# Will this change to a Trainium2 kernel pass its check?

The kernel runs 3 model parts in a row (tinyllama, hgrn, minicpm2) on the 8 cores of one Trainium2 chip. It is written with Tile and Bass and kept as a source tree under src/, which a build step joins into one file. The check builds it, runs it in the instruction-level simulator with the race detector on, and compares the outputs with a reference. The source before the change passes.

## The change

~~~diff
--- a/src/common/consts.py
+++ b/src/common/consts.py
@@ -1,5 +1,6 @@
 from src.common.types import ALU, BF16, F32, P
 from src.common.arena import Buf
+from src.common.stream import Load
 MASKED = -1.0e30
 PLAN = [
     Buf("ident", (P, P), BF16, "start", "end"),
@@ -34,17 +35,20 @@
 class Vectors:
     def __init__(self, kit):
         self.kit, self.rows, self.cols, self.used, self.at = kit, kit.take("vec_rows"), kit.take("vecs"), 0, {}
+        self.moves = []
         kit.nc.vector.memset(self.rows[:], 0.0)
     def add(self, name, src, n, width=P):
         self.at[name] = self.used
-        self.kit.stream.small(self.rows[self.used : self.used + n, 0:width], src.rearrange("(n w) -> n w", w=width))
+        self.moves.append((self.rows[self.used : self.used + n, 0:width], src.rearrange("(n w) -> n w", w=width)))
         self.used += n
     def add_copies(self, name, src, copies):
         self.at[name] = self.used
         w = src.shape[-1]
         for i in range(copies):
-            self.kit.stream.small(self.rows[self.used : self.used + 1, i * w : (i + 1) * w], src[:, :])
+            self.moves.append((self.rows[self.used : self.used + 1, i * w : (i + 1) * w], src[:, :]))
         self.used += 1
+    def loads(self):
+        return [Load(self.rows, tuple(self.moves))]
     def finish(self):
         ps = self.kit.bank("tr", [P, P], dtype=BF16)
         self.kit.nc.tensor.transpose(ps[:], self.rows[:], self.kit.consts.ident[:])
--- a/src/common/glu.py
+++ b/src/common/glu.py
@@ -28,7 +28,7 @@
             now = self.halves(i, ps)
             late and late()
             late = now
-        late()
+        return late()
     def tile(self, i):
         nc, lo, t = self.kit.nc, self.tiles[i], self.hid.shape[-1]
         if i == 0:
@@ -45,9 +45,10 @@
         nc.vector.tensor_mul(both[:], ps[:], self.factors.out[:].unsqueeze(1).to_broadcast([P, 2, t]))
         nc.scalar.activation(act[:], both[:, 0, :], ACT.Silu)
         def join():
-            nc.vector.tensor_mul(self.hid[:, i, :], act[:], both[:, 1, :])
+            made = nc.vector.tensor_mul(self.hid[:, i, :], act[:], both[:, 1, :])
             if self.box is not None and i % 2:
                 self.kit.line.gather(self.box[:, :, i - 1 : i + 1, :], self.hid[:, i - 1 : i + 1, :])
+            return made
         return join
 def parts(kit, name, hid, w_down, part):
     tiles = range(hid.shape[1])
--- a/src/common/rope.py
+++ b/src/common/rope.py
@@ -1,8 +1,7 @@
+from src.common.stream import Load
 from src.common.types import BF16, P
-def load_table(kit, name, src):
-    tok = kit.take(name)
-    kit.stream.small(tok[:, :, 0, :], src.rearrange("(j p) e -> p j e", p=P))
-    return tok
+def table_load(tok, src):
+    return Load(tok, ((tok[:, :, 0, :], src.rearrange("(j p) e -> p j e", p=P)),))
 def tables(kit, tok, out):
     nc = kit.nc
     tiles = tok.shape[1]
--- a/src/common/stream.py
+++ b/src/common/stream.py
@@ -19,8 +19,6 @@
                     self.nc.sync.dma_start(out=out, in_=src).then_inc(sem, 16)
             if after is not None:
                 self.tc.add_manual_dep(section, after.ins.name, SYNC, reason="leave the DMA engines to the exchange")
-    def small(self, out, src):
-        self.nc.sync.dma_start(out=out, in_=src)
 def strips(out, src, count):
     n = src.shape[-1] // count
     cut = [slice(i * n, (i + 1) * n) for i in range(count)]
--- a/src/minicpm2/plan.py
+++ b/src/minicpm2/plan.py
@@ -19,8 +19,7 @@
     Buf("m_spread", (B, HEADS), BF16, "start", "m_attend"),
     Buf("m_qb", (P, (PAIRS + 1) * HEADS), BF16, "h_ffn", "m_attend"),
     Buf("m_sq", (P, KT, B), BF16, "m_qkv", "m_ffn"),
-    Buf("m_xg", (P, KT, B), F32, "m_qkv", "m_qkv"),
-    Buf("m_h", (P, KT, B), BF16, "m_qkv", "m_qkv"),
+    Buf("m_xg", (P, KT, B), BF16, "m_qkv", "m_qkv"),
     Buf("m_rstd_col", (B, 1), F32, "m_qkv", "m_qkv"),
     Buf("m_rstd", (P, B), F32, "m_qkv", "m_qkv"),
     Buf("m_raw", (P, G + 1, B), BF16, "m_qkv", "m_qkv"),
--- a/src/minicpm2/qkv.py
+++ b/src/minicpm2/qkv.py
@@ -27,24 +27,21 @@
     nc = kit.nc
     x, w = kit.kept["m_x"], kit.kept.pop("m_w_qkv")
     rot = kit.kept["m_mats"][0]
-    sq, xg, h, rstd = (kit.take(f"m_{name}") for name in ("sq", "xg", "h", "rstd"))
+    sq, xg, rstd, col = (kit.take(f"m_{name}") for name in ("sq", "xg", "rstd", "rstd_col"))
+    nc.vector.tensor_mul(xg[:], x, kit.vectors.cols_of("m_g_a", KT).unsqueeze(2).to_broadcast([P, KT, B]))
     nc.scalar.activation(sq[:], x, ACT.Square)
-    ps = kit.bank("acc", [B, 1])
-    first = accumulate(nc, ps[:], [(sq[:, k, :], kit.consts.ones_col[:]) for k in range(KT)])
-    nc.vector.tensor_mul(xg[:], x, kit.vectors.cols_of("m_g_a", KT).unsqueeze(2).to_broadcast([P, KT, B]))
-    col = kit.take("m_rstd_col")
-    norms.finish(kit, col[:], ps[:], 1.0 / D)
-    norms.spread(kit, col[:], rstd[:])
-    nc.vector.tensor_mul(h[:], xg[:], rstd[:].unsqueeze(1).to_broadcast([P, KT, B]))
-    raw, turned = kit.take("m_raw"), kit.bank("acc", [P, G + 1, B])
+    sums = kit.bank("tr", [B, 1])
+    first = accumulate(nc, sums[:], [(sq[:, k, :], kit.consts.ones_col[:]) for k in range(KT)])
+    norms.finish(kit, col[:], sums[:], 1.0 / D)
     ps = kit.bank("acc", [P, G + 1, B])
     for g in range(G + 1):
-        accumulate(nc, ps[:, g, :], [(w[:, k, g * P : (g + 1) * P], h[:, k, :]) for k in range(KT)])
-    nc.scalar.mul(raw[:, 0:G, :], ps[:, 0:G, :], SCALE)
-    nc.vector.tensor_copy(raw[:, G, :], ps[:, G, :])
+        accumulate(nc, ps[:, g, :], [(w[:, k, g * P : (g + 1) * P], xg[:, k, :]) for k in range(KT)])
+    norms.spread(kit, col[:], rstd[:])
+    raw, turned = kit.take("m_raw"), kit.bank("acc", [P, G + 1, B])
+    nc.vector.tensor_mul(raw[:], ps[:], rstd[:].unsqueeze(1).to_broadcast([P, G + 1, B]))
     nc.tensor.matmul(turned[:], rot[:], raw[:], start=True, stop=True)
     place(kit, turned)
-    values(kit, h, w)
+    values(kit, xg, w, col)
     return first
 def place(kit, turned):
     nc, qb, kT = kit.nc, kit.kept["m_qb"], kit.kept["m_kT"]
@@ -52,14 +49,14 @@
     for half in range(2):
         part = slice(E * half, E * half + E)
         src = turned[part].rearrange("p g (i d) -> p d i g", d=2)[:, half]
-        nc.vector.tensor_copy(slots[part, :, G * half : G * half + G], src[:, :, 0:G])
+        nc.vector.tensor_scalar_mul(slots[part, :, G * half : G * half + G], src[:, :, 0:G], SCALE)
         nc.vector.tensor_copy(kT[part, :, PAST], src[:, :, G])
-def values(kit, h, w):
+def values(kit, xg, w, col):
     nc = kit.nc
     v_new, v_rep = kit.take("m_v_new"), kit.take("m_v_rep")
     ps = kit.bank("acc", [B, E])
-    accumulate(nc, ps[:], [(h[:, k, :], w[:, k, Q + K :]) for k in range(KT)])
-    nc.scalar.copy(v_new[:], ps[:].unsqueeze(1).to_broadcast([B, 2, E]))
+    accumulate(nc, ps[:], [(xg[:, k, :], w[:, k, Q + K :]) for k in range(KT)])
+    nc.scalar.mul(v_new[:], ps[:].unsqueeze(1).to_broadcast([B, 2, E]), col[:])
     rep = kit.bank("acc", [v_rep.shape[0], P])
     nc.tensor.matmul(rep[:], kit.kept["m_mats"][2][:], v_new[:], start=True, stop=True)
     nc.scalar.copy(v_rep[:], rep[:])
--- a/src/schedule.py
+++ b/src/schedule.py
@@ -44,18 +44,20 @@
     push = kit.stream.push
     push(t_embed.loads(kit))
     kit.start()
-    t_embed.small_loads(kit)
-    push(t_qkv.loads(kit))
+    push(t_embed.small_loads(kit) + t_qkv.loads(kit))
     kit.find_core()
     push(t_oproj.loads(kit))
+def vectors(kit):
+    t_vectors.add(kit)
+    h_vectors.add(kit)
+    m_setup.vectors(kit)
+    return kit.vectors.loads()
 def first_layer(kit):
     push = kit.stream.push
     t_qkv.double_key(kit)
     t_embed.run(kit)
     t_qkv.run(kit)
-    for layer in (t_vectors.add, h_vectors.add, m_setup.vectors):
-        layer(kit)
-    push(t_ffn.loads(kit))
+    push(vectors(kit) + t_ffn.loads(kit))
     t_attention.start(kit)
     t_attention.scores(kit, 0)
     t_attention.scores(kit, 1)
@@ -68,7 +70,6 @@
     kit.vectors.finish()
     h_project.biases(kit)
     m_setup.matrices(kit)
-    kit.warm(4)
     for c in range(COUNT):
         t_oproj.run(kit, c)
     kit.warm(4)
@@ -83,24 +84,22 @@
     steps.run(wave[:2])
     push(m_cache.key_loads(kit))
     steps.run(wave[2:3])
-    h_enter.fold_gain(kit, behind=t_ffn.close(kit, 0))
+    t_ffn.close(kit, 0)
     h_enter.send(kit, 0)
     push(m_qkv.loads(kit))
-    steps.run(wave[3:])
+    steps.run(wave[3:-1])
+    h_enter.fold_gain(kit, behind=wave[-1]())
     push(h_ffn.down_loads(kit))
     h_enter.send_sums(kit, 0)
     t_ffn.down(kit, 1)
     steps.run(h_project.steps(kit, 0))
-    kit.warm(2)
     h_oproj.send(kit, 0, after=outputs.store_gathered(kit, 0, kit.kept["h_in"][0][0], kit.outs[0]))
     t_ffn.close(kit, 1)
     h_enter.send(kit, 1)
     m_cache.turn_keys(kit, Evac(kit.nc), range(0, 2))
     h_enter.send_sums(kit, 1)
     m_cache.turn_keys(kit, Evac(kit.nc), range(2, 6))
-    kit.warm(2)
     h_oproj.run(kit, 0)
-    kit.warm(2)
     steps.run(h_project.steps(kit, 1))
     h_oproj.send(kit, 1, after=outputs.store_gathered(kit, 1, kit.kept["h_in"][1][0], kit.outs[0]))
     push(m_cache.value_loads(kit), after=kit.kept["h_arrived"])
@@ -109,23 +108,23 @@
     m_setup.blanks(kit)
     m_qkv.double(kit)
     m_cache.turn_keys(kit, Evac(kit.nc), range(6, 12))
-    kit.warm(3)
     down = h_ffn.down(kit, 0)
     steps.run(down.steps())
     steps.run(h_ffn.gate_up(kit, 1).steps())
     kit.warm(3)
-    steps.run(h_ffn.down(kit, 1).steps())
+    down = h_ffn.down(kit, 1)
+    steps.run(down.steps())
+    push(m_oproj.loads(kit) + m_ffn.loads(kit) + m_ffn.down_loads(kit), after=down.arrived[1])
 def third_layer(kit):
     m_qkv.enter(kit)
     done = Outputs(kit)
     toks = [done.turn(c, kit.kept["h_y"][c]) for c in range(COUNT)]
     mark = m_qkv.run(kit)
-    kit.stream.push(m_oproj.loads(kit) + m_ffn.loads(kit) + m_ffn.down_loads(kit), after=mark)
+    for c in range(COUNT):
+        done.store(c, toks[c], kit.outs[1], after=mark)
     m_attention.scores(kit)
     m_attention.mix(kit)
-    mark = m_oproj.run(kit)
-    for c in range(COUNT):
-        done.store(c, toks[c], kit.outs[1], after=mark)
+    m_oproj.run(kit)
     m_ffn.run(kit)
     m_close.run(kit)
 
--- a/src/tinyllama/embed.py
+++ b/src/tinyllama/embed.py
@@ -8,8 +8,9 @@
     return [whole(x[j], kit.ins["tinyllama_x"][j * P : (j + 1) * P, :]) for j in range(TILES)]
 def small_loads(kit):
     gain = kit.kept["t_gain_raw"] = kit.take("t_gain_raw")
-    kit.stream.small(gain[:], kit.ins["tinyllama_g_a"].rearrange("(p k) -> p k", k=KT))
-    kit.kept["t_tables"] = [rope.load_table(kit, f"t_{name}_tok", kit.ins[f"tinyllama_{name}"]) for name in ("cos", "sin")]
+    kit.kept["t_tables"] = toks = [kit.take(f"t_{name}_tok") for name in ("cos", "sin")]
+    tables = [rope.table_load(tok, kit.ins[f"tinyllama_{name}"]) for tok, name in zip(toks, ("cos", "sin"))]
+    return [whole(gain, kit.ins["tinyllama_g_a"].rearrange("(p k) -> p k", k=KT)), *tables]
 def run(kit):
     nc = kit.nc
     x, hT, fac, gain = kit.kept.pop("t_x"), kit.take("t_hT"), kit.take("t_fac"), kit.take("t_gain")
~~~

## Review

The change moves small loads into the stream queue, reorders the m_qkv norm, and moves several pushes. First question: in src/schedule.py, what order do the loads, the vectors, the warms and the phases take before the change?

~~~text
$ cat -n src/schedule.py | sed -n '1,80p'
1	from src.common import boxes, consts, outputs, steps, warm, workspace
2	from src.common.arena import Arena
3	from src.common.banks import Banks
4	from src.common.chunks import COUNT
5	from src.common.evac import Evac
6	from src.common.exchange import Line
7	from src.common.kit import Kit
8	from src.common.outputs import Outputs
9	from src.common.stream import Stream
10	from src.common.types import PE, POOL
11	from src.hgrn import enter as h_enter
12	from src.hgrn import ffn as h_ffn
13	from src.hgrn import oproj as h_oproj
14	from src.hgrn import plan as h_plan
15	from src.hgrn import project as h_project
16	from src.hgrn import vectors as h_vectors
17	from src.minicpm2 import attention as m_attention
18	from src.minicpm2 import cache as m_cache
19	from src.minicpm2 import close as m_close
20	from src.minicpm2 import ffn as m_ffn
21	from src.minicpm2 import oproj as m_oproj
22	from src.minicpm2 import plan as m_plan
23	from src.minicpm2 import qkv as m_qkv
24	from src.minicpm2 import setup as m_setup
25	from src.tinyllama import attention as t_attention
26	from src.tinyllama import embed as t_embed
27	from src.tinyllama import ffn as t_ffn
28	from src.tinyllama import oproj as t_oproj
29	from src.tinyllama import plan as t_plan
30	from src.tinyllama import qkv as t_qkv
31	from src.tinyllama import vectors as t_vectors
32	def run(tc, ins, outs):
33	    plan = [*consts.PLAN, *workspace.PLAN, *boxes.PLAN, *outputs.PLAN, *warm.PLAN, *t_plan.PLAN, *h_plan.PLAN, *m_plan.PLAN]
34	    with tc.sbuf_pool(name="arena", bufs=1) as sbuf, tc.psum_pool(name="banks", bufs=1) as psum:
35	        arena = Arena(sbuf, plan)
36	        mail = boxes.Boxes(arena)
37	        kit = Kit(tc, tc.nc, ins, outs, arena, Banks(psum), Stream(tc), mail, Line(tc, mail.all()))
38	        with tc.manual_schedule(engines={PE, POOL}):
39	            first_loads(kit)
40	            first_layer(kit)
41	            second_layer(kit)
42	            third_layer(kit)
43	def first_loads(kit):
44	    push = kit.stream.push
45	    push(t_embed.loads(kit))
46	    kit.start()
47	    t_embed.small_loads(kit)
48	    push(t_qkv.loads(kit))
49	    kit.find_core()
50	    push(t_oproj.loads(kit))
51	def first_layer(kit):
52	    push = kit.stream.push
53	    t_qkv.double_key(kit)
54	    t_embed.run(kit)
55	    t_qkv.run(kit)
56	    for layer in (t_vectors.add, h_vectors.add, m_setup.vectors):
57	        layer(kit)
58	    push(t_ffn.loads(kit))
59	    t_attention.start(kit)
60	    t_attention.scores(kit, 0)
61	    t_attention.scores(kit, 1)
62	    t_attention.mix(kit, 0)
63	    t_attention.scores(kit, 2)
64	    t_attention.mix(kit, 1)
65	    t_oproj.send(kit, 0)
66	    t_attention.mix(kit, 2)
67	    t_oproj.send(kit, 1)
68	    kit.vectors.finish()
69	    h_project.biases(kit)
70	    m_setup.matrices(kit)
71	    kit.warm(4)
72	    for c in range(COUNT):
73	        t_oproj.run(kit, c)
74	    kit.warm(4)
75	    wave = t_ffn.gate_up(kit, 0).wave_steps(4)
76	    mark = wave[0]()
77	    push(t_ffn.down_loads(kit) + h_project.loads(kit) + h_oproj.loads(kit) + h_ffn.loads(kit), after=mark)
78	    steps.run(wave[1:])
79	    t_ffn.down(kit, 0)
80	def second_layer(kit):
~~~

The diff removes m_h, narrows m_xg to BF16 and moves a sum to bank tr. Next: how does src/minicpm2/qkv.py use these tiles and banks before the change, from its start on?

~~~text
$ cat -n src/minicpm2/qkv.py | sed -n '1,70p'
1	from src.common import norms
2	from src.common.chunks import COUNT, WIDTH
3	from src.common.matmul import accumulate
4	from src.common.stream import Load
5	from src.common.types import ACT, P
6	from src.common.weights import rows
7	from src.minicpm2.config import B, D, E, G, KT, OWNERS, PAIRS, PAST, SCALE
8	Q, K = G * 2 * E, 2 * E
9	def loads(kit):
10	    kit.kept["m_w_once"] = once = kit.take("m_w_once")
11	    q, k, v = (rows(kit.ins[f"minicpm2_w_{name}"]) for name in "qkv")
12	    n = G * E
13	    return [Load(once, ((once[:, :, 0:n], q), (once[:, :, n : n + E], k), (once[:, :, n + E :], v)))]
14	def double(kit):
15	    once, w = kit.kept.pop("m_w_once"), kit.take("m_w_qkv")
16	    heads = once[:, :, 0 : (G + 1) * E].rearrange("p k (g e) -> p k g e", e=E)
17	    twice = w[:, :, 0 : Q + K].rearrange("p k (g d e) -> p k g d e", g=G + 1, d=2)
18	    for d in range(2):
19	        kit.nc.gpsimd.tensor_copy(twice[:, :, :, d, :], heads)
20	    kit.nc.gpsimd.tensor_copy(w[:, :, Q + K :], once[:, :, (G + 1) * E :])
21	    kit.kept["m_w_qkv"] = w
22	def enter(kit):
23	    x = kit.boxes.next(COUNT - 1, B)
24	    kit.line.gather(x, kit.kept["h_y"][COUNT - 1][:, :, WIDTH - B : WIDTH])
25	    kit.kept["m_x"] = x[:, 0:OWNERS].rearrange("p r j t -> p (r j) t")
26	def run(kit):
27	    nc = kit.nc
28	    x, w = kit.kept["m_x"], kit.kept.pop("m_w_qkv")
29	    rot = kit.kept["m_mats"][0]
30	    sq, xg, h, rstd = (kit.take(f"m_{name}") for name in ("sq", "xg", "h", "rstd"))
31	    nc.scalar.activation(sq[:], x, ACT.Square)
32	    ps = kit.bank("acc", [B, 1])
33	    first = accumulate(nc, ps[:], [(sq[:, k, :], kit.consts.ones_col[:]) for k in range(KT)])
34	    nc.vector.tensor_mul(xg[:], x, kit.vectors.cols_of("m_g_a", KT).unsqueeze(2).to_broadcast([P, KT, B]))
35	    col = kit.take("m_rstd_col")
36	    norms.finish(kit, col[:], ps[:], 1.0 / D)
37	    norms.spread(kit, col[:], rstd[:])
38	    nc.vector.tensor_mul(h[:], xg[:], rstd[:].unsqueeze(1).to_broadcast([P, KT, B]))
39	    raw, turned = kit.take("m_raw"), kit.bank("acc", [P, G + 1, B])
40	    ps = kit.bank("acc", [P, G + 1, B])
41	    for g in range(G + 1):
42	        accumulate(nc, ps[:, g, :], [(w[:, k, g * P : (g + 1) * P], h[:, k, :]) for k in range(KT)])
43	    nc.scalar.mul(raw[:, 0:G, :], ps[:, 0:G, :], SCALE)
44	    nc.vector.tensor_copy(raw[:, G, :], ps[:, G, :])
45	    nc.tensor.matmul(turned[:], rot[:], raw[:], start=True, stop=True)
46	    place(kit, turned)
47	    values(kit, h, w)
48	    return first
49	def place(kit, turned):
50	    nc, qb, kT = kit.nc, kit.kept["m_qb"], kit.kept["m_kT"]
51	    slots = qb[:].rearrange("p (i s) -> p i s", s=2 * G * (PAIRS + 1))
52	    for half in range(2):
53	        part = slice(E * half, E * half + E)
54	        src = turned[part].rearrange("p g (i d) -> p d i g", d=2)[:, half]
55	        nc.vector.tensor_copy(slots[part, :, G * half : G * half + G], src[:, :, 0:G])
56	        nc.vector.tensor_copy(kT[part, :, PAST], src[:, :, G])
57	def values(kit, h, w):
58	    nc = kit.nc
59	    v_new, v_rep = kit.take("m_v_new"), kit.take("m_v_rep")
60	    ps = kit.bank("acc", [B, E])
61	    accumulate(nc, ps[:], [(h[:, k, :], w[:, k, Q + K :]) for k in range(KT)])
62	    nc.scalar.copy(v_new[:], ps[:].unsqueeze(1).to_broadcast([B, 2, E]))
63	    rep = kit.bank("acc", [v_rep.shape[0], P])
64	    nc.tensor.matmul(rep[:], kit.kept["m_mats"][2][:], v_new[:], start=True, stop=True)
65	    nc.scalar.copy(v_rep[:], rep[:])
66	    kit.kept["m_v_rep"] = v_rep
~~~

The tile plans are given to an Arena in src/schedule.py line 35. Next: how does src/common/arena.py place a Buf by its start and end phases, and does it assert on the phase in which a tile is taken?

~~~text
$ cat -n src/common/arena.py | sed -n '1,80p'
1	from dataclasses import dataclass
2	from concourse import mybir
3	from src.common.chunks import COUNT
4	from src.common.epochs import INDEX
5	ALIGN = 64
6	LIMIT = 207 * 1024
7	SMALL = 1024
8	@dataclass(frozen=True)
9	class Buf:
10	    name: str
11	    shape: tuple
12	    dtype: object
13	    born: str
14	    dies: str
15	    @property
16	    def bytes(self):
17	        n = mybir.dt.size(self.dtype)
18	        for extent in self.shape[1:]:
19	            n *= extent
20	        return -(-n // ALIGN) * ALIGN
21	    def meets(self, other):
22	        return INDEX[self.born] <= INDEX[other.dies] and INDEX[other.born] <= INDEX[self.dies]
23	def each(name, shape, dtype, born, dies):
24	    return [Buf(f"{name}{c}", shape, dtype, born, dies) for c in range(COUNT)]
25	def fit(order):
26	    at, top, placed = {}, 0, []
27	    for b in order:
28	        spot = 0
29	        for lo, hi in sorted((at[p.name], at[p.name] + p.bytes) for p in placed if p.meets(b)):
30	            if spot + b.bytes <= lo:
31	                break
32	            spot = max(spot, hi)
33	        at[b.name] = spot
34	        top = max(top, spot + b.bytes)
35	        placed.append(b)
36	    return at, top
37	def pack(bufs, rounds=600):
38	    order = sorted(bufs, key=lambda b: (b.bytes < SMALL, INDEX[b.born] - INDEX[b.dies], -b.bytes))
39	    large = sum(b.bytes >= SMALL for b in bufs)
40	    at, top = fit(order)
41	    seed = 1
42	    for _ in range(rounds):
43	        if top <= LIMIT:
44	            break
45	        seed = (seed * 1103515245 + 12345) % 2**31
46	        i, j = seed // 7 % large, seed // 7919 % large
47	        trial = list(order)
48	        trial.insert(j, trial.pop(i))
49	        found = fit(trial)
50	        if found[1] <= top:
51	            order, (at, top) = trial, found
52	    assert top <= LIMIT, f"the plan needs {top} bytes a partition"
53	    return at
54	class Arena:
55	    def __init__(self, pool, bufs):
56	        self.pool, self.bufs, self.at = pool, {b.name: b for b in bufs}, pack(bufs)
57	        assert len(self.bufs) == len(bufs), "two buffers of one name"
58	    def take(self, name):
59	        b = self.bufs.pop(name)
60	        return self.pool.tile(list(b.shape), b.dtype, name=name, offset=self.at[name])
61	    def again(self, name):
62	        b = self.bufs[name]
63	        return self.pool.tile(list(b.shape), b.dtype, name=name, offset=self.at[name])
64	    def take_chunks(self, name, count):
65	        return [self.take(f"{name}{i}") for i in range(count)]
~~~

src/common/arena.py showed offsets packed by epoch overlap only. Open hazards: a lost wait on reused SBUF, and a None source for a dependency. Next: what do wave_steps and join in src/common/glu.py return?

~~~text
$ cat -n src/common/glu.py | sed -n '1,80p'
1	from src.common import norms
2	from src.common.matmul import accumulate
3	from src.common.types import ACT, P
4	class GateUp:
5	    def __init__(self, kit, feed, weights, tiles, factors, hid, box=None):
6	        self.kit, self.feed, self.weights, self.tiles, self.factors, self.hid = kit, feed, weights, tiles, factors, hid
7	        self.box = box
8	    def steps(self):
9	        return [lambda i=i: self.tile(i) for i in range(len(self.tiles))]
10	    def wave_steps(self, parts):
11	        return [*[lambda n=n: self.wave(n, parts) for n in range(parts)], self.settle]
12	    def wave(self, n, parts):
13	        nc, t = self.kit.nc, self.hid.shape[-1]
14	        if n == 0:
15	            self.banks = [self.kit.bank("acc", [P, 2, t]) for _ in self.tiles]
16	            self.factors.sums()
17	        lo, hi = len(self.feed) * n // parts, len(self.feed) * (n + 1) // parts
18	        for ps, first in zip(self.banks, self.tiles):
19	            for at, (k, x) in enumerate(self.feed[lo:hi], lo):
20	                for half, w in enumerate(self.weights):
21	                    done = nc.tensor.matmul(ps[:, half, :], w.at(k, first, P), x, start=at == half == 0, stop=at == len(self.feed) - 1, skip_group_check=True)
22	        if n == 0:
23	            self.factors.spread()
24	        return done
25	    def settle(self):
26	        late = None
27	        for i, ps in enumerate(self.banks):
28	            now = self.halves(i, ps)
29	            late and late()
30	            late = now
31	        late()
32	    def tile(self, i):
33	        nc, lo, t = self.kit.nc, self.tiles[i], self.hid.shape[-1]
34	        if i == 0:
35	            self.factors.sums()
36	        ps = self.kit.bank("acc", [P, 2, t])
37	        for half, w in enumerate(self.weights):
38	            accumulate(nc, ps[:, half, :], [(w.at(k, lo, P), x) for k, x in self.feed])
39	        if i == 0:
40	            self.factors.spread()
41	        self.halves(i, ps)()
42	    def halves(self, i, ps):
43	        nc, t = self.kit.nc, self.hid.shape[-1]
44	        both, act = self.kit.glu_work(i)
45	        nc.vector.tensor_mul(both[:], ps[:], self.factors.out[:].unsqueeze(1).to_broadcast([P, 2, t]))
46	        nc.scalar.activation(act[:], both[:, 0, :], ACT.Silu)
47	        def join():
48	            nc.vector.tensor_mul(self.hid[:, i, :], act[:], both[:, 1, :])
49	            if self.box is not None and i % 2:
50	                self.kit.line.gather(self.box[:, :, i - 1 : i + 1, :], self.hid[:, i - 1 : i + 1, :])
51	        return join
52	def parts(kit, name, hid, w_down, part):
53	    tiles = range(hid.shape[1])
54	    def group(s):
55	        cols = [(2 * s + j) * P for j in range(2)]
56	        return [(lambda bank, j=j: bank[:, j, :], [(w_down.at(i, col, P), hid[:, i, :]) for i in tiles]) for j, col in enumerate(cols)]
57	    groups = [(group(s), part[:, s]) for s in range(part.shape[1])]
58	    kit.pipeline.run(name, groups, [P, 2, hid.shape[-1]], [hid, *w_down.tiles], kit.boxes.hid)
59	def close(kit, got, x1, out):
60	    nc = kit.nc
61	    ps = kit.bank("tr", list(x1.shape))
62	    for r in range(got.shape[1]):
63	        nc.tensor.matmul(ps[:].rearrange("p j t -> p (j t)"), kit.consts.ident[:], got[:, r].rearrange("p j t -> p (j t)"), start=r == 0, stop=r == got.shape[1] - 1)
64	    return nc.vector.tensor_add(out, ps[:], x1)
65	class Down:
66	    def __init__(self, kit, box, w_down, tiles, x1, out):
67	        self.kit, self.box, self.w, self.tiles, self.x1, self.out = kit, box, w_down, tiles, x1, out
68	        self.arrived = {}
69	    def steps(self):
70	        pairs = range(0, len(self.tiles), 2)
71	        return [*[lambda i=i: self.pair(i) for i in pairs], self.leave]
72	    def pair(self, first):
73	        nc, t, last = self.kit.nc, self.out.shape[-1], len(self.tiles)
74	        if first == 0:
75	            self.ps = self.kit.bank("acc", [P, 2, t])
76	        for r in range(self.box.shape[1]):
77	            for i in range(first, min(first + 2, last)):
78	                for j in range(2):
79	                    begin, end = first == r == i == j == 0, r == self.box.shape[1] - 1 and i == last - 1
80	                    lhsT = self.w.at(r * last + i, j * P, P)
~~~

wave_steps(4) gives four waves and settle, so wave[-1]() now returns the last join's nc.vector.tensor_mul. Open: what does arrived hold at src/common/glu.py lines 80 and after, since the final weights push now waits on down.arrived[1]?

~~~text
$ cat -n src/common/glu.py | sed -n '72,110p'
72	    def pair(self, first):
73	        nc, t, last = self.kit.nc, self.out.shape[-1], len(self.tiles)
74	        if first == 0:
75	            self.ps = self.kit.bank("acc", [P, 2, t])
76	        for r in range(self.box.shape[1]):
77	            for i in range(first, min(first + 2, last)):
78	                for j in range(2):
79	                    begin, end = first == r == i == j == 0, r == self.box.shape[1] - 1 and i == last - 1
80	                    lhsT = self.w.at(r * last + i, j * P, P)
81	                    done = nc.tensor.matmul(self.ps[:, j, :], lhsT, self.box[:, r, i, :], start=begin, stop=end, skip_group_check=True)
82	                    self.arrived.setdefault(first // 2, done)
83	    def leave(self):
84	        self.kit.nc.vector.tensor_add(self.out, self.ps[:], self.x1)
~~~

arrived is keyed by first // 2 and holds the first PE matmul of each pair, so key 1 exists with more than two tiles. Next: how many tiles does Down get in src/hgrn/ffn.py, and when are the hgrn feed-forward weights taken?

~~~text
$ cat -n src/hgrn/ffn.py | sed -n '1,60p'
1	from src.common import glu, norms
2	from src.common.stream import Load
3	from src.common.types import CORES, P
4	from src.common.weights import Weights, rows, zipped
5	from src.hgrn.config import D, HID_TILES, KT, OWN, OWNERS
6	def loads(kit):
7	    kit.kept["h_w_gu"] = pair = [Weights(kit, f"h_w_{name}", KT, 1) for name in ("gate", "up")]
8	    return zipped(*[w.loads((0, rows(kit.ins[f"hgrn_w_m{name}"]))) for w, name in zip(pair, ("gate", "up"))])
9	def down_loads(kit):
10	    tile = kit.take("h_w_down.0")
11	    kit.kept["h_w_down"] = Weights(kit, "h_w_down", CORES * len(HID_TILES), 1, [tile])
12	    return [Load(tile, ((tile[:], rows(kit.ins["hgrn_w_mdown"][:, kit.own_clipped(OWN, D)])),))]
13	def gate_up(kit, c):
14	    gx_all, ss_all = kit.kept["h_feed"][c]
15	    rstd, hid = kit.take(f"h_rstd{c}"), kit.take(f"h_hid{c}")
16	    factors = norms.Factors(kit, ss_all[0:OWNERS, :], kit.take(f"h_rstd_col{c}"), rstd, D)
17	    feed = [(k, gx_all[:, k // 2, k % 2, :]) for k in range(KT)]
18	    return glu.GateUp(kit, feed, kit.kept["h_w_gu"], HID_TILES, factors, hid, box(kit, c))
19	def box(kit, c):
20	    return kit.boxes.hidden(c * len(HID_TILES), len(HID_TILES))
21	def down(kit, c):
22	    y = kit.take(f"h_y{c}")
23	    kit.kept.setdefault("h_y", []).append(y)
24	    return glu.Down(kit, box(kit, c), kit.kept["h_w_down"], HID_TILES, kit.kept["h_x1"][c][:], y[:])
~~~

The length of HID_TILES was not shown there; it is in src/hgrn/config.py. Next: src/minicpm2/plan.py decides where the earlier-pushed m_oproj and m_ffn weights may lie; which birth and death epochs does it give them, and the small tiles of m_qkv?

~~~text
$ cat -n src/minicpm2/plan.py | sed -n '1,60p'
1	from src.common import weights
2	from src.common.arena import Buf
3	from src.common.types import BF16, CORES, F32, P
4	from src.minicpm2.config import B, CACHE_PARTS, D, E, G, HEADS, HID, HID_TILES, KT, PAIRS, PAST, POS_TILES
5	ROW = PAST + 1
6	QKV = G * 2 * E + 2 * E + E
7	PLAN = [
8	    *weights.bufs("m_k_sb", B, POS_TILES * E, CACHE_PARTS, "t_wave1", "h_ffn"),
9	    Buf("m_v_sb", (P, B, POS_TILES * E), BF16, "h_ffn", "m_attend"),
10	    Buf("m_kT", (P, PAIRS, ROW), BF16, "h_mix", "m_attend"),
11	    Buf("m_w_once", (P, KT, (G + 2) * E), BF16, "t_wave2", "h_ffn"),
12	    Buf("m_w_qkv", (P, KT, QKV), BF16, "h_ffn", "m_qkv"),
13	    Buf("m_w_o", (E, G, D), BF16, "h_close", "m_mix"),
14	    *weights.bufs("m_w_gate", KT, HID, 1, "h_ffn1", "m_ffn"),
15	    *weights.bufs("m_w_up", KT, HID, 1, "h_ffn1", "m_ffn"),
16	    Buf("m_w_down", (P, HID_TILES, D), BF16, "h_close", "m_ffn"),
17	    Buf("m_rot", (P, P), BF16, "start", "m_qkv"),
18	    Buf("m_pick", (P, E), BF16, "start", "m_mix"),
19	    Buf("m_spread", (B, HEADS), BF16, "start", "m_attend"),
20	    Buf("m_qb", (P, (PAIRS + 1) * HEADS), BF16, "h_ffn", "m_attend"),
21	    Buf("m_sq", (P, KT, B), BF16, "m_qkv", "m_ffn"),
22	    Buf("m_xg", (P, KT, B), F32, "m_qkv", "m_qkv"),
23	    Buf("m_h", (P, KT, B), BF16, "m_qkv", "m_qkv"),
24	    Buf("m_rstd_col", (B, 1), F32, "m_qkv", "m_qkv"),
25	    Buf("m_rstd", (P, B), F32, "m_qkv", "m_qkv"),
26	    Buf("m_raw", (P, G + 1, B), BF16, "m_qkv", "m_qkv"),
27	    Buf("m_v_new", (B, 2, E), BF16, "m_qkv", "m_attend"),
28	    Buf("m_v_rep", (HEADS, P), BF16, "m_qkv", "m_attend"),
29	    Buf("m_p", (HEADS, ROW), BF16, "m_attend", "m_attend"),
30	    Buf("m_top", (HEADS, 1), F32, "m_attend", "m_attend"),
31	    Buf("m_sum", (HEADS, 1), F32, "m_attend", "m_attend"),
32	    Buf("m_pT", (P, POS_TILES + 3, HEADS), BF16, "m_attend", "m_attend"),
33	    Buf("m_diag", (HEADS, 2, HEADS), BF16, "h_ffn", "m_attend"),
34	    Buf("m_halves", (P, HEADS), BF16, "m_attend", "m_mix"),
35	    Buf("m_mix", (E, B, G), BF16, "m_mix", "m_mix"),
36	    Buf("m_part", (P, KT, B), BF16, "m_mix", "m_ffn"),
37	    Buf("m_x1", (P, KT, B), F32, "m_mix", "m_close"),
38	    Buf("m_gx", (P, KT, B), BF16, "m_ffn", "m_ffn"),
39	    Buf("m_sq2", (P, KT, B), BF16, "m_ffn", "m_ffn"),
40	    Buf("m_rstd2", (B, 1), F32, "m_ffn", "m_ffn"),
41	    Buf("m_rstd_t", (P, B), F32, "m_ffn", "m_ffn"),
42	    Buf("m_both", (P, 2, HID_TILES, B), F32, "m_ffn", "m_ffn"),
43	    Buf("m_act", (P, HID_TILES, B), F32, "m_ffn", "m_ffn"),
44	    Buf("m_hid", (P, HID_TILES, B), BF16, "m_ffn", "m_ffn"),
45	    Buf("m_last", (P, KT, B), BF16, "m_ffn", "m_close"),
46	    Buf("m_y", (P, KT, B), BF16, "m_close", "end"),
47	    Buf("m_y_tok", (B, D), BF16, "m_close", "end"),
48	]
~~~

The plan gives m_w_o and m_w_down the birth h_close, and m_w_gate and m_w_up the birth h_ffn1. Next: src/common/epochs.py sets INDEX; what is the epoch order, and which tiles anywhere die at h_ffn1 or h_close?

~~~text
$ grep -rnE 'EPOCHS|INDEX|"t_close"|"h_close"|"h_ffn1?"\)|"h_ffn1"|"h_ffn"|HID_TILES =|^    ".*",$' src
src/minicpm2/config.py:13:HID_TILES = 4
src/minicpm2/plan.py:8:    *weights.bufs("m_k_sb", B, POS_TILES * E, CACHE_PARTS, "t_wave1", "h_ffn"),
src/minicpm2/plan.py:9:    Buf("m_v_sb", (P, B, POS_TILES * E), BF16, "h_ffn", "m_attend"),
src/minicpm2/plan.py:11:    Buf("m_w_once", (P, KT, (G + 2) * E), BF16, "t_wave2", "h_ffn"),
src/minicpm2/plan.py:12:    Buf("m_w_qkv", (P, KT, QKV), BF16, "h_ffn", "m_qkv"),
src/minicpm2/plan.py:13:    Buf("m_w_o", (E, G, D), BF16, "h_close", "m_mix"),
src/minicpm2/plan.py:14:    *weights.bufs("m_w_gate", KT, HID, 1, "h_ffn1", "m_ffn"),
src/minicpm2/plan.py:15:    *weights.bufs("m_w_up", KT, HID, 1, "h_ffn1", "m_ffn"),
src/minicpm2/plan.py:16:    Buf("m_w_down", (P, HID_TILES, D), BF16, "h_close", "m_ffn"),
src/minicpm2/plan.py:20:    Buf("m_qb", (P, (PAIRS + 1) * HEADS), BF16, "h_ffn", "m_attend"),
src/minicpm2/plan.py:33:    Buf("m_diag", (HEADS, 2, HEADS), BF16, "h_ffn", "m_attend"),
src/common/outputs.py:4:PLAN = each("y_tok", (HALF, HALVES, 2 * P), BF16, "h_ffn1", "m_close")
src/common/arena.py:4:from src.common.epochs import INDEX
src/common/arena.py:22:        return INDEX[self.born] <= INDEX[other.dies] and INDEX[other.born] <= INDEX[self.dies]
src/common/arena.py:38:    order = sorted(bufs, key=lambda b: (b.bytes < SMALL, INDEX[b.born] - INDEX[b.dies], -b.bytes))
src/common/epochs.py:2:    "start",
src/common/epochs.py:3:    "t_qkv",
src/common/epochs.py:4:    "t_attend",
src/common/epochs.py:5:    "t_mix",
src/common/epochs.py:6:    "t_ffn",
src/common/epochs.py:7:    "t_wave0",
src/common/epochs.py:8:    "t_wave1",
src/common/epochs.py:9:    "t_wave2",
src/common/epochs.py:10:    "t_wave3",
src/common/epochs.py:11:    "h_project",
src/common/epochs.py:12:    "h_mix",
src/common/epochs.py:13:    "h_ffn",
src/common/epochs.py:14:    "h_ffn1",
src/common/epochs.py:15:    "h_close",
src/common/epochs.py:16:    "m_qkv",
src/common/epochs.py:17:    "m_attend",
src/common/epochs.py:18:    "m_mix",
src/common/epochs.py:19:    "m_ffn",
src/common/epochs.py:20:    "m_close",
src/common/epochs.py:21:    "end",
src/common/epochs.py:23:INDEX = {name: i for i, name in enumerate(ORDER)}
src/common/boxes.py:4:HID_TILES = 8
src/tinyllama/config.py:8:HID_TILES = (0, 128, 256, 384, 512, HID - 128)
src/hgrn/config.py:9:HID_TILES = (0, 128, 256, 384)
src/hgrn/plan.py:9:    Buf("h_w_o", (CT, 2 * CORES, OWN), BF16, "t_attend", "h_ffn"),
(52 lines in all)
~~~

The four-tile hgrn HID_TILES gives down.arrived the keys 0 and 1, so that lookup exists, and h_ffn1 precedes h_close. Next: which hgrn tiles in src/hgrn/plan.py, sources of late sends among them, die before the m_w_o and m_w_gate births?

~~~text
$ grep -rnE 'Buf\(|each\(|bufs\(' src/hgrn/plan.py
8:    *weights.bufs("h_w_yuf", KT, 3 * CH, 1, "t_attend", "h_mix"),
9:    Buf("h_w_o", (CT, 2 * CORES, OWN), BF16, "t_attend", "h_ffn"),
10:    *weights.bufs("h_w_gate", KT, HID, 1, "t_attend", "h_ffn1"),
11:    *weights.bufs("h_w_up", KT, HID, 1, "t_attend", "h_ffn1"),
12:    *weights.bufs("h_w_down", CORES * len(HID_TILES), OWN, 1, "t_wave3", "h_close"),
13:    Buf("h_half_bias", (CT, 2), F32, "start", "h_mix"),
14:    *each("h_sq0", (P, 2, WIDTH), BF16, "t_wave0", "h_mix"),
15:    *each("h_ss0", (1, WIDTH), F32, "t_wave0", "h_mix"),
16:    Buf("y_all", (HALF, HALVES, 8 * OWN), BF16, "h_project", "h_ffn"),
17:    *each("h_rstd0_col", (HALF, HALVES), F32, "h_project", "h_mix"),
18:    *each("h_rstd0", (P, WIDTH), F32, "h_project", "h_mix"),
19:    *[Buf(f"h_{name}{m}", (CT, 3 if name == "pre" else 1, WIDTH), F32, "h_project", "h_mix") for m in range(2) for name in SCRATCH],
20:    *[b for m in range(2) for b in each(f"h_trail{m}_", (CT, 1, WIDTH), F32, "h_project", "h_mix")],
21:    *each("h_mixT", (CT, 2, WIDTH), BF16, "h_project", "h_mix"),
22:    *each("h_x1", (P, 2, WIDTH), F32, "h_mix", "h_close"),
23:    *each("h_sq", (P, 2, WIDTH), BF16, "h_mix", "h_ffn"),
24:    *each("h_gx", (P, 2, WIDTH), BF16, "h_mix", "h_ffn1"),
25:    *each("h_ss", (1, WIDTH), F32, "h_mix", "h_ffn1"),
26:    *each("h_rstd_col", (HALF, HALVES), F32, "h_ffn", "h_ffn1"),
27:    *each("h_rstd", (P, WIDTH), F32, "h_ffn", "h_ffn1"),
28:    *each("h_hid", (P, len(HID_TILES), WIDTH), BF16, "h_ffn", "h_close"),
29:    *each("h_y", (P, 2, WIDTH), BF16, "h_ffn", "m_close"),
~~~

h_hid lives to h_close, so the weights born at h_close or h_ffn1 cannot take its bytes, while h_gx and h_ss die at h_ffn1 and may yield to m_w_o. src/schedule.py line 8 takes Outputs from src/common/outputs.py, and the change moves its stores ahead of the attention. Next: what does Outputs.store read, what buffers does it take, and does it gather through boxes in a fixed order?

~~~text
$ cat -n src/common/outputs.py | sed -n '1,45p'
1	from src.common.arena import each
2	from src.common.chunks import HALF, HALVES, WIDTH
3	from src.common.types import BF16, P
4	PLAN = each("y_tok", (HALF, HALVES, 2 * P), BF16, "h_ffn1", "m_close")
5	def store_gathered(kit, c, y_all, out):
6	    nc, tok = kit.nc, kit.arena.again("y_all")
7	    cores = y_all.shape[1]
8	    for i in range(HALVES):
9	        for lo in range(0, cores, 4):
10	            ps = kit.bank("tr", [HALF, 8, P], dtype=BF16)
11	            for r in range(lo, lo + 4):
12	                for j in range(2):
13	                    done = nc.tensor.transpose(ps[:, 2 * (r - lo) + j, :], y_all[:, r, j, i * HALF : (i + 1) * HALF], kit.consts.ident[:])
14	            nc.scalar.copy(tok[:, i, lo * 2 * P : (lo + 4) * 2 * P], ps[:].rearrange("p k f -> p (k f)"))
15	        row = c * WIDTH + i * HALF
16	        nc.sync.dma_start(out=out[row : row + HALF, :], in_=tok[:, i, :])
17	    return done
18	class Outputs:
19	    def __init__(self, kit):
20	        self.kit, self.places = kit, kit.boxes.outputs()
21	    def turn(self, c, y):
22	        nc = self.kit.nc
23	        tok = self.kit.take(f"y_tok{c}")
24	        ps = self.kit.bank("tr", [HALF, HALVES, 2, P], dtype=BF16)
25	        for i in range(HALVES):
26	            for j in range(2):
27	                nc.tensor.transpose(ps[:, i, j, :], y[:, j, i * HALF : (i + 1) * HALF], self.kit.consts.ident[:])
28	        nc.scalar.copy(tok[:], ps[:].rearrange("p i j f -> p i (j f)"))
29	        return tok
30	    def store(self, c, tok, out, after=None):
31	        owners = out.shape[-1] // (2 * P)
32	        for i in range(HALVES):
33	            got, lo = self.places.pop(0), c * WIDTH + i * HALF
34	            self.kit.line.gather(got, tok[:, i, :], "R p f -> S p R f", after)
35	            done = self.kit.nc.sync.dma_start(out=out[lo : lo + HALF, :].rearrange("p (r f) -> p r f", r=owners), in_=got[:, 0:owners, :])
36	        return done
~~~

Outputs.store gathers into kit.boxes.outputs() on every core. Next: in src/common/boxes.py, which boxes share bytes with the output places?

~~~text
$ cat -n src/common/boxes.py | sed -n '1,70p'
1	from src.common.arena import Buf
2	from src.common.chunks import COUNT, HALF, WIDTH
3	from src.common.types import BF16, CORES, F32, P
4	HID_TILES = 8
5	PLAN = [
6	    *[Buf(f"box{c}{i}", (P, CORES * 2 * WIDTH), BF16, "start", "end") for c in range(COUNT) for i in range(2)],
7	    *[Buf(f"row_box{c}{i}", (CORES, WIDTH), F32, "start", "end") for c in range(COUNT) for i in range(2)],
8	    Buf("hid_box", (P, CORES * HID_TILES * WIDTH), BF16, "start", "end"),
9	]
10	class Boxes:
11	    def __init__(self, arena):
12	        self.wide = [[arena.take(f"box{c}{i}") for i in range(2)] for c in range(COUNT)]
13	        self.rows = [[arena.take(f"row_box{c}{i}") for i in range(2)] for c in range(COUNT)]
14	        self.hid = arena.take("hid_box")
15	        self.turn, self.row_turn = [0] * COUNT, [0] * COUNT
16	    def all(self):
17	        pairs = [box for kind in (self.wide, self.rows) for pair in kind for box in pair]
18	        return [box[:] for box in (*pairs, self.hid)]
19	    def next(self, c, width=WIDTH, parts=2):
20	        box = self.wide[c][self.turn[c] % 2]
21	        self.turn[c] += 1
22	        return box[:, 0 : CORES * parts * width].rearrange("p (r j t) -> p r j t", r=CORES, j=parts)
23	    def next_row(self, c):
24	        box = self.rows[c][self.row_turn[c] % 2]
25	        self.row_turn[c] += 1
26	        return box[:]
27	    def outputs(self):
28	        n = CORES * 2 * P
29	        flat = [self.hid[0:HALF, i * n : (i + 1) * n] for i in range(CORES * HID_TILES * WIDTH // n)]
30	        return [x.rearrange("p (r f) -> p r f", r=CORES) for x in flat]
31	    def spare(self, c):
32	        n = CORES * 2 * WIDTH
33	        return self.hid[:, c * n : (c + 1) * n].rearrange("p (r j t) -> p r j t", r=CORES, j=2)
34	    def hidden(self, first, tiles):
35	        lo, n = first * CORES * WIDTH, tiles * CORES * WIDTH
36	        return self.hid[:, lo : lo + n].rearrange("p (r i t) -> p r i t", r=CORES, i=tiles)
~~~

src/common/boxes.py lines 27 to 36 put output places, spare(c) and hidden boxes all in hid_box. Next: over the whole of src, who uses boxes and line.gather or line.scatter, and what are COUNT, WIDTH and HALF?

~~~text
$ grep -rnE 'boxes\.(hid|spare|next|hidden|outputs|next_row)|line\.(gather|scatter)|^(COUNT|WIDTH|HALF|HALVES|B|D|OWN|OWNERS|CORES|TILES|KT|P)\b.*=|^[A-Z, ]+ = [0-9]' src
src/minicpm2/config.py:2:B = 24
src/minicpm2/config.py:3:PAIRS = 12
src/minicpm2/config.py:4:D = 1536
src/minicpm2/config.py:5:KT = 12
src/minicpm2/config.py:6:G = 3
src/minicpm2/config.py:7:E = 64
src/minicpm2/config.py:8:PAST = 640
src/minicpm2/config.py:12:HID = 480
src/minicpm2/config.py:14:SCALE = 0.125
src/minicpm2/config.py:15:DEPTH = 0.194
src/minicpm2/config.py:16:OWNERS = 6
src/minicpm2/ffn.py:43:    last, got = kit.take("m_last"), kit.boxes.next(0, B, KT)
src/minicpm2/ffn.py:48:    kit.line.gather(got, last[:])
src/minicpm2/qkv.py:23:    x = kit.boxes.next(COUNT - 1, B)
src/minicpm2/qkv.py:24:    kit.line.gather(x, kit.kept["h_y"][COUNT - 1][:, :, WIDTH - B : WIDTH])
src/minicpm2/oproj.py:11:    w, mix, part, got = kit.kept.pop("m_w_o"), kit.take("m_mix"), kit.take("m_part"), kit.boxes.next(COUNT - 1, B, KT)
src/minicpm2/oproj.py:19:    kit.line.gather(got, part[:])
src/common/warm.py:3:N = 256
src/common/outputs.py:20:        self.kit, self.places = kit, kit.boxes.outputs()
src/common/outputs.py:34:            self.kit.line.gather(got, tok[:, i, :], "R p f -> S p R f", after)
src/common/arena.py:5:ALIGN = 64
src/common/arena.py:6:LIMIT = 207 * 1024
src/common/arena.py:7:SMALL = 1024
src/common/stream.py:3:RING = 24
src/common/chunks.py:1:TOKENS = 384
src/common/chunks.py:2:COUNT = 2
src/common/chunks.py:3:WIDTH = TOKENS // COUNT
src/common/chunks.py:4:HALF = 96
src/common/chunks.py:5:HALVES = WIDTH // HALF
src/common/exchange.py:4:MOVES = 48
src/common/workspace.py:4:RING = 2
src/common/types.py:5:P = 128
src/common/types.py:6:CORES = 8
src/common/glu.py:50:                self.kit.line.gather(self.box[:, :, i - 1 : i + 1, :], self.hid[:, i - 1 : i + 1, :])
src/common/glu.py:58:    kit.pipeline.run(name, groups, [P, 2, hid.shape[-1]], [hid, *w_down.tiles], kit.boxes.hid)
src/common/pipeline.py:1:BANKS = 4
src/common/norms.py:2:EPS = 1e-6
src/tinyllama/config.py:2:D = 2048
src/tinyllama/config.py:3:KT = 16
src/tinyllama/config.py:4:HEADS = 4
(72 lines in all)
~~~

m_x and the m_oproj box are consecutive turns of wide[1], and m_xg shrinks from 12 times 24 times 4, or 1152 bytes, below SMALL. Arena packing was not recomputed. Question for the check: does the changed kernel pass?

## Verdict

1. The change puts small loads into stream sections, moves the last weight push, the output stores and fold_gain, and defers m_qkv's normalization.
2. fold_gain: settle now returns a nc.vector multiply.
3. Weights: arrived[1] exists (tiles 0 and 2 start pairs). h_hid and h_w_down live to h_close, so m_w_o and m_w_down avoid them. The second hidden exchange implies h_gx and h_ss were delivered.
4. Stores weigh most: they write peers' hid_box (boxes.py 29), shared with hidden boxes. Formerly m_oproj guarded them. Now the qkv matmul needs sq from m_x, gathered from the h_y that each peer makes in Down.leave after its hidden-box matmuls. m_x and the m_oproj box lie in wide[1], not hid_box.
5. qkv: rstd scales raw after the matmul, SCALE scales only queries, col scales values.
6. Open: packing, because m_xg drops below SMALL and the search order may change; likely it still fits. The likely result is a pass.

Forecast: passes.

## The check

~~~text
tile_stack_tinyllama_hgrn_minicpm2.py: 48 modules, 1542 lines
Relative error of output 0 in the simulator: 4.787e-03
Relative error of output 1 in the simulator: 6.377e-03
Relative error of output 2 in the simulator: 6.138e-03
1 passed
~~~

## What the pass rests on

The changed kernel passed with relative errors below 1e-2, so packing held. The peers' hid_box is guarded by the after= mark, but POOL order may guard it too. Next: where does lib/concourse/tile.py describe wait_inc, what waits for its arrivals, and its rules for reusing a destination?

~~~text
$ grep -rnE 'def wait_inc|def remote_dma_broadcast|last_trigger|def wait_entry_barrier|waits? for the arrivals|acquire' lib/concourse/tile.py
(library or docs, not printed)
~~~

The grep pointed to lib/concourse/tile.py lines 727 to 760 and 620 to 660. Next: does a later send wait for arrivals that an earlier wait_inc announced, and which operations besides acquired buffers does the docstring of wait_inc list?

~~~text
$ cat -n lib/concourse/tile.py | sed -n '727,806p'
(library or docs, not printed)
~~~

Next: what do lines 600 to 660 of lib/concourse/tile.py say that a send inherits, and when the kernel itself must order a write to a peer's destination?

~~~text
$ cat -n lib/concourse/tile.py | sed -n '596,662p'
(library or docs, not printed)
~~~

wait_inc on a slot of the collective (not a kept semaphore), without block_collective, executes nothing itself, and the stores neither read nor write the m_x box; norms.finish on gpsimd, traced in m_qkv.run, also holds POOL behind the mark. Next: does sending the stores before m_qkv.run, without the mark, race with peers' hidden-box reads?

The stores on POOL are held until the m_x arrival, by the mark on the qkv sums matmul and by norms.finish, traced before them on POOL. That arrival carries each peer's h_y of chunk 1, made after its Down matmuls. Place 3 covers 6144 to 8192 of hid_box, inside the chunk 1 hidden box from 4 x 8 x 192 = 6144 on. Sent earlier without the mark, a fast core's write can meet a slow peer's Down matmul still reading those bytes.

~~~diff
--- a/src/schedule.py
+++ b/src/schedule.py
@@ -119,9 +119,9 @@
     m_qkv.enter(kit)
     done = Outputs(kit)
     toks = [done.turn(c, kit.kept["h_y"][c]) for c in range(COUNT)]
-    mark = m_qkv.run(kit)
     for c in range(COUNT):
-        done.store(c, toks[c], kit.outs[1], after=mark)
+        done.store(c, toks[c], kit.outs[1])
+    m_qkv.run(kit)
     m_attention.scores(kit)
     m_attention.mix(kit)
     m_oproj.run(kit)
~~~

Data race: the race detector likely reports a RaceCondition between a peer's remote write of the output rows and the PE matmul reads of hid_box in the second hgrn Down, on place 3.

~~~text
tile_stack_tinyllama_hgrn_minicpm2.py: 48 modules, 1542 lines
E   concourse.bass_interp.WorkerRaceCondition: Worker process crashed during simulation: 1 (exit code 1), 2 (exit code 1), 3 (exit code 1), 4 (exit code 1), 6 (exit code 1), 7 (exit code 1), 8 (exit code 1)
E   Worker 1 raised bass_rust.RaceCondition: Multi-core race on hid_box_108: prior op issued by core 0, current op issued by core 1 (detected on core 0)
E   WRITE(hid_box_108) without proper synchronization with prior op READ(hid_box_108) which is core 0 PE instruction #3049, but this WRITE is only synchronized with core 0 PE instructions through #2985.
E   Prior Instruction I-2695 :  PE Matmult out=[dt.float32@acc136_2691_set+192:[[384, 128], [1, 192]]] in=[dt.bfloat16@hid_box_108_set+6336:[[12288, 128], [1, 192]], dt.bfloat16@h_w_down.0_1569_set+384:[[8192, 128], [1, 128]]] start_tensor_calc=False stop_tensor_calc=False tile_size=(128, 128) tile_position=(0, 0) ldweights=False  layer=timed_kernel
E   Current Instruction I-2810 :  PL RemoteDMABroadcastHostgenTriggerAnt wait:S[DMAHOSTGEN3_88]>=96 out=[dt.bfloat16@hid_box_108_set+6144:[[12288, 96], [1, 2048]]] in=[dt.bfloat16@y_tok1_2794_set+256:[[512, 96], [1, 256]]] contiguous_bytes=512 remote_sem=151 remote_sem_name=collective_26_88 local_sem_update=SyncUpdate(sync_type='semaphore', id=184, ant_name='DMAHOSTGEN3_88', update_mode='sem-add-imm', update_value=16, update_reg=None) src_stride_d=0 src_stride_i=262144 src_stride_j=0 dst_stride_s=512 dst_stride_i=262144 dst_stride_j=0 dim_i=96 dim_j=1 dst_shared=False cce=0 cce_dtype=0 replica_group_size=8 port_peer_only=False  layer=timed_kernel
E   Prior READ AP: PhysicalAccessPattern(ap=[[12288, 128], [1, 192]], offset=6336, dtype=dt.bfloat16, dynamic_ap_info=None, memref='hid_box_108', memsetref='hid_box_108_set', shape_register=None, bass_ap=None)
E   Current WRITE AP: PhysicalAccessPattern(ap=[[12288, 96], [1, 256]], offset=6400, dtype=dt.bfloat16, dynamic_ap_info=None, memref='hid_box_108', memsetref='hid_box_108_set', shape_register=None, bass_ap=None)
E   Shadow view of prior READ:1765
E   Shadow view of current WRITE:1854
E   Prior Instruction Traceback:
E     File "test_sim_stack_tinyllama_hgrn_minicpm2.py", line 1161, in test_tile_stack_tinyllama_hgrn_minicpm2
E       _rtest()
E     File "test_sim_stack_tinyllama_hgrn_minicpm2.py", line 867, in test_tile_stack_tinyllama_hgrn_minicpm2
E       _ret = tile_stack_tinyllama_hgrn_minicpm2_kernel(tc, ins, outs)
E     File "src/main.py:8, in tile_stack_tinyllama_hgrn_minicpm2_kernel
E       schedule__run(tc, ins, outs)
E     File "src/schedule.py:41, in schedule__run
E       schedule__second_layer(kit)
E     File "src/schedule.py:116, in schedule__second_layer
E       common_steps__run(down.steps())
E     File "src/common/steps.py:3, in common_steps__run
E       step()
E     File "src/common/glu.py:72, in <lambda>
E       return [*[lambda i=i: self.pair(i) for i in pairs], self.leave]
E     File "src/common/glu.py:82, in pair
E       done = nc.tensor.matmul(self.ps[:, j, :], lhsT, self.box[:, r, i, :], start=begin, stop=end, skip_group_check=True)
E   Current Instruction Traceback:
E     File "test_sim_stack_tinyllama_hgrn_minicpm2.py", line 1161, in test_tile_stack_tinyllama_hgrn_minicpm2
E       _rtest()
E     File "test_sim_stack_tinyllama_hgrn_minicpm2.py", line 867, in test_tile_stack_tinyllama_hgrn_minicpm2
E       _ret = tile_stack_tinyllama_hgrn_minicpm2_kernel(tc, ins, outs)
E     File "src/main.py:8, in tile_stack_tinyllama_hgrn_minicpm2_kernel
E       schedule__run(tc, ins, outs)
E     File "src/schedule.py:42, in schedule__run
E       schedule__third_layer(kit)
E     File "src/schedule.py:123, in schedule__third_layer
E       done.store(c, toks[c], kit.outs[1])
E     File "src/common/outputs.py:34, in store
E       self.kit.line.gather(got, tok[:, i, :], "R p f -> S p R f", after)
E     File "src/common/exchange.py:15, in gather
...
E       trigger = self.tc.nc.gpsimd.remote_dma_broadcast_einops(
E     File "concourse/bass.py", line 830, in remote_dma_broadcast_einops
E   (The other workers' errors are in this exception's `raised`, and on stderr.)
1 failed
~~~

## Why

In the changed src/schedule.py, Outputs.store follows m_qkv.run, and its sends depend on the mark, a PE matmul over sq, which is computed from m_x. m_x is gathered from h_y, which each core adds up in Down.leave from the bank that its hidden-box matmuls fill. The stores write peers' hid_box, where place 3 (6144 to 8192) lies in the second hidden box. With the stores traced before m_qkv.run and without the mark, the run raised RaceCondition: core 1's write against core 0's PE read of hid_box. That patch changed the mark and the trace order together, so the runs do not separate the two. To carry away: stores into hid_box held when traced after m_qkv.run with an after= mark, and raced when traced before it without one.

Read before the verdict: src/schedule.py:1-80, src/minicpm2/qkv.py:1-70, src/common/arena.py:1-80, src/common/glu.py:1-80, src/common/glu.py:72-110, src/hgrn/ffn.py:1-60, src/minicpm2/plan.py:1-60, src/common/outputs.py:1-45, src/common/boxes.py:1-70.
